# Will this change to a Trainium2 kernel pass its check?

The kernel runs 3 model parts in a row (gptneo, difft, gpt2xl) on the 8 cores of one Trainium2 chip. It is written with Tile and Bass and kept as a source tree under src/, which a build step joins into one file. The check builds it, runs it in the instruction-level simulator with the race detector on, and compares the outputs with a reference. The source before the change passes.

## The change

~~~diff
--- /dev/null
+++ b/src/common/chunks.py
@@ -0,0 +1,24 @@
+PARTS = {2048: ((12, 0), (4, 1536)), 1536: ((12, 0),), 1600: ((16, 0),)}
+def pieces(width, chunks):
+    out, at = [], 0
+    for n, first in PARTS[width]:
+        lo, hi = max(at, chunks.start), min(at + n, chunks.stop)
+        if lo < hi:
+            out.append((lo, hi, at, n, first))
+        at += n
+    return out
+def columns(rows, width, chunks):
+    p = width // sum(n for n, _ in PARTS[width])
+    for lo, hi, at, n, first in pieces(width, chunks):
+        yield lo, hi, rows[:, first : first + n * p].rearrange("t (p c) -> t c p", c=n)[:, lo - at : hi - at, :]
+def chunk(rows, width, c):
+    return next(columns(rows, width, range(c, c + 1)))[2][:, 0, :]
+def matrix(dst, src, width):
+    p = width // sum(n for n, _ in PARTS[width])
+    return [
+        (dst[:, lo:hi, :], src[first : first + n * p, :].rearrange("(p c) n -> p c n", c=n)) for lo, hi, _, n, first in pieces(width, range(0, 99))
+    ]
+def vector(dst, src, width):
+    p = width // sum(n for n, _ in PARTS[width])
+    return [(dst[:, lo:hi], src[first : first + n * p].rearrange("(p c) -> p c", c=n)) for lo, hi, _, n, first in pieces(width, range(0, 99))]
+
--- a/src/common/consts.py
+++ b/src/common/consts.py
@@ -41,31 +41,39 @@
     dve.tensor_copy(out=m.cb[:], in_=m.cst[:]).then_inc(s.cst_v, 1)
     for eng in (k.pe, k.act, k.pool):
         eng.wait_ge(s.cst_v, 2)
-    columns(k, 0, m.vrow0[:], [J["g_a"], J["b_a"]], m.vc1[:, :32])
+    for v in ("g_a", "b_a"):
+        landed(dve, k, J[v])
+    dve.tensor_copy(out=m.vc1[:, :32], in_=m.vb1[:, :32]).then_inc(s.cst_v, 1)
     for eng in (k.act, dve):
         eng.wait_ge(s.cst_v, 3)
 def vectors(k, at, n, i):
-    m = k.m
-    x = lambda *names: [J["x_" + v] for v in names]
-    calls = (
-        None, (m.vrow1, [J[v] for v in ("b_o", "g_m", "b_m", "b_down", "b_up")], m.vc1[:, 32:]), (m.vrow2, [J["d_g_a"], J["d_g_m"]], m.vc2[:]),
-        (m.lamr, [J["lam"]], m.lamc[:]), (m.vrow3, x("g_a", "b_a", "b_o", "g_m", "b_m", "b_down"), m.vc3[:]),
-        (m.vrow4, x("b_q", "b_k", "b_v", "b_up"), m.vc4[:]), (m.vrow5, x("b_last"), m.vc5[:]),
-    )
-    columns(k, i, calls[i][0][:], *calls[i][1:])
+    m, dve = k.m, k.dve
+    if i == 0:
+        x = [J["x_" + v] for v in ("g_a", "b_a", "b_o", "g_m", "b_m", "b_down")]
+        for j in (*(J[f"{v}{h}"] for v in ("b_o", "g_m", "b_m", "b_down") for h in range(2)), J["d_g_a"], J["d_g_m"], *x):
+            landed(dve, k, j)
+        dve.tensor_copy(out=m.vc1[:, 32:96], in_=m.vb1[:, 32:])
+        dve.tensor_copy(out=m.vc2[:], in_=m.vb2[:])
+        dve.tensor_copy(out=m.vc3[:], in_=m.vb3[:])
+        return
+    rows, names, out = (
+        (m.vrow1, ("b_up",), m.vc1[:, 96:]), (m.lamr, ("lam",), m.lamc[:]), (m.vrow4, ("x_b_q", "x_b_k", "x_b_v", "x_b_up"), m.vc4[:]),
+        (m.vrow5, ("x_b_last",), m.vc5[:]),
+    )[i - 1]
+    columns(k, i, rows[:], [J[v] for v in names], out)
 def settle(k, at, n):
     landed(k.dve, k, J["x_core"])
     k.dve.tensor_copy(out=k.m.selown[:], in_=k.m.x_core[:, : k.m.selown.shape[1]]).then_inc(k.s.cst_v, 1)
     for eng in (k.pe, k.act, k.pool, k.dve):
-        eng.wait_ge(k.s.cst_v, 10)
+        eng.wait_ge(k.s.cst_v, 8)
 def columns(k, i, rows, loaded, out):
     n, width = rows.shape
     for j in loaded:
         landed(k.pe, k, j)
-    if i:
+    if i > 1:
         k.pe.wait_ge(k.s.cst_v, 2 + i)
     ps = k.bank[7][:].bitcast(BF16)[:width, :n]
     k.pe.transpose(ps, rows, k.m.identb[:n, :n]).then_inc(k.s.cst_pe, 1)
-    k.dve.wait_ge(k.s.cst_pe, i + 1)
+    k.dve.wait_ge(k.s.cst_pe, i)
     k.dve.tensor_copy(out=out, in_=ps).then_inc(k.s.cst_v, 1)
 
--- a/src/common/own.py
+++ b/src/common/own.py
@@ -1,3 +1,4 @@
+from src.common.chunks import chunk
 from src.common.ctx import ACT, ALU, AX
 PE, DVE, NORM = 2, 10, 3
 TABLE = "natural_log_exp_and_others"
@@ -8,7 +9,8 @@
     if q >= 2:
         k.dve.wait_ge(sent, 16 * (q // 2))
     return h, sent
-def fold(k, e, rx, parts, sel, p, chunks, a, alone=False):
+def fold(k, e, rx, parts, sel, width, chunks, a, alone=False):
+    p = width // chunks
     pe, s = k.pe, k.s
     pe.wait_ge(*rx)
     if e:
@@ -17,7 +19,7 @@
     out = k.bank[7][:p, : chunks * n * a].rearrange("p (c t) -> p c t", c=chunks)
     for t, rows in enumerate(parts):
         for c in range(chunks):
-            last = pe.matmul(out[:, c, t * a : t * a + a], rows[:, c * p : c * p + p], sel, start=True, stop=True)
+            last = pe.matmul(out[:, c, t * a : t * a + a], chunk(rows, width, c), sel, start=True, stop=True)
     last.then_inc(s.ex_pe, PE if alone else 1)
     return out
 def add(k, e, out, psum, res, alone=False):
--- a/src/common/rows.py
+++ b/src/common/rows.py
@@ -1,4 +1,5 @@
 from src.common import exchange
+from src.common.chunks import columns
 from src.common.ctx import ACT, BF16, G
 def evacuate(k, n, out, width, after=()):
     b = n % G
@@ -32,7 +33,10 @@
             eng.wait_ge(*pair)
         eng.wait_ge(s.gfull[b], n // G + 1)
         copy = eng.tensor_copy if n % 2 else eng.copy
-        copy(out=out[:tok, c0 * p : (c0 + here) * p], in_=bank[:tok, : here * p]).then_inc(s.gfree[b], 1)
+        src = bank[:tok, : here * p].rearrange("t (c p) -> t c p", p=p)
+        for lo, hi, dst in columns(out[:tok, :], chunks * p, range(c0, c0 + here)):
+            last = copy(out=dst, in_=src[:, lo - c0 : hi - c0, :])
+        last.then_inc(s.gfree[b], 1)
         n += 1
     return n
 def publish(k, at, n, i, yT, e, dst):
--- a/src/difft/exchange.py
+++ b/src/difft/exchange.py
@@ -29,7 +29,7 @@
     m, s = k.m, k.s
     e, tok = E[f"p{g}"], tokens(g)
     x = m.res[:, :C, tok]
-    ps = own.fold(k, e, (getattr(s, f"a2a_p{g}"), exchange.SENDERS), recv(k, g), m.sel16, 128, C, A)
+    ps = own.fold(k, e, (getattr(s, f"a2a_p{g}"), exchange.SENDERS), recv(k, g), m.sel16, D, C, A)
     own.add(k, e, x, ps, m.y0T[:, :C, tok])
     own.sums(k, e, Q[f"p{g}"], x, 128, C, mean=False)
 def attn_norm(k, at, n, g, load):
@@ -38,6 +38,6 @@
     m, s = k.m, k.s
     e = E[f"e{g}"]
     t0, t1 = GROUPS[g][0] * A, (GROUPS[g][-1] + 1) * A
-    ps = own.fold(k, e, (getattr(s, f"a2a_e{g}"), exchange.SENDERS), recv(k, g), m.sel16, 128, C, A, alone=True)
+    ps = own.fold(k, e, (getattr(s, f"a2a_e{g}"), exchange.SENDERS), recv(k, g), m.sel16, D, C, A, alone=True)
     own.add(k, e, m.y1T[:, :, t0:t1], ps, m.res[:, :C, tokens(g)], alone=True)
 
--- a/src/difft/plan.py
+++ b/src/difft/plan.py
@@ -36,19 +36,20 @@
     return getattr(k.m, f"{name}_{2 - i % 2 if i else 0}")
 def small(k):
     i, m = k.ins, k.m
-    row = lambda name, at: Load("d_" + name, m.vrow2[at : at + C, :], i["difft_" + name].rearrange("(c p) -> c p", p=128))
-    return [row("g_a", 0), row("g_m", C), Load("lam", m.lamr[:], i["difft_lam"][:, :])]
-def matrix(k, name, p=128):
-    return k.ins["difft_w_" + name].rearrange("(c p) n -> p c n", p=p)
+    col = lambda name, at: Load("d_" + name, m.vb2[:, at : at + C], i["difft_" + name].rearrange("(p c) -> p c", c=C))
+    return [col("g_a", 0), col("g_m", C), Load("lam", m.lamr[:], i["difft_lam"][:, :])]
+def matrix(k, name):
+    return k.ins["difft_w_" + name].rearrange("(p c) n -> p c n", c=C)
 def attention_loads(k, gate):
     i, m = k.ins, k.m
+    gate = [*gate, (k.s.ag_h2, 16)]
     turn = lambda name, j, half: Load(f"{name}{half}", m.csr[:, j, :, half, :], i["difft_" + name].rearrange("(t p) f -> p t f", p=128), gate)
     return [
         turn("cos", 0, 0), turn("cos", 0, 1), turn("sin", 1, 0), turn("sin", 1, 1), Load("g_h", m.ghr[:], i["difft_g_h"][:].partition_broadcast(128), gate),
-        *(Load("d_w" + n, getattr(m, "d_w" + n)[:], matrix(k, n), gate) for n in "qkv"), Load("d_wo", m.d_wo[:], matrix(k, "o", E), gate),
+        *(Load("d_w" + n, getattr(m, "d_w" + n)[:], matrix(k, n), gate) for n in "qkv"), Load("d_wo", m.d_wo[:], k.ins["difft_w_o"].rearrange("(c p) n -> p c n", p=E), gate),
     ]
 def gate_loads(k, gate):
     return [Load("d_gate", k.m.d_gate[:], matrix(k, "mgate"), gate), Load("d_up", k.m.d_up[:], matrix(k, "mup"), gate)]
 def down_load(k, gate):
-    return [Load("d_dn", k.m.d_dn[:], matrix(k, "mdown"), [*gate, (k.s.ag_i2, 16)])]
+    return [Load("d_dn", k.m.d_dn[:], k.ins["difft_w_mdown"].rearrange("(c p) n -> p c n", p=128), [*gate, (k.s.ag_i2, 16)])]
 
--- a/src/gpt2xl/enter.py
+++ b/src/gpt2xl/enter.py
@@ -1,4 +1,5 @@
 from src.common import exchange, own, rows
+from src.common.chunks import chunk
 from src.common.ctx import ACT, ALU, G
 from src.gpt2xl.config import A, B, B_A, B_O, C, D, G_A, P
 from src.order import E
@@ -38,12 +39,12 @@
         pe.wait_ge(s.gfree[b], (n + half) // G)
         for j in range(8):
             c = half * 8 + j
-            last = pe.matmul(k.bank[b][:P, j * B : j * B + B], m.x3n[:, c * P : c * P + P], m.selx, start=True, stop=True)
+            last = pe.matmul(k.bank[b][:P, j * B : j * B + B], chunk(m.x3n[:], D, c), m.selx, start=True, stop=True)
         last.then_inc(s.gfull[b], 1)
     b = (n + 2) % G
     pe.wait_ge(s.gfree[b], (n + 2) // G)
     for c in range(C):
-        last = pe.matmul(k.bank[b][:P, c * A : c * A + A], m.x3[:, c * P : c * P + P], m.selown[:], start=True, stop=True)
+        last = pe.matmul(k.bank[b][:P, c * A : c * A + A], chunk(m.x3[:], D, c), m.selown[:], start=True, stop=True)
     last.then_inc(s.gfull[b], 1)
     cols = lambda first, n, w: m.vc3[:, first : first + n].unsqueeze(2).to_broadcast([P, n, w])
     for half in range(2):
--- a/src/gpt2xl/exchange.py
+++ b/src/gpt2xl/exchange.py
@@ -5,7 +5,7 @@
 def attn_out(k, at, n):
     m, s = k.m, k.s
     e, q, x = E["x0"], Q["x0"], m.x_own[:]
-    ps = own.fold(k, e, (s.a2a_x0, exchange.SENDERS), [m.x_recv[:]], m.sel6, P, C, A)
+    ps = own.fold(k, e, (s.a2a_x0, exchange.SENDERS), [m.x_recv[:]], m.sel6, D, C, A)
     own.add(k, e, x, ps, x)
     own.sums(k, e, q, x, P, C, mean=True)
     own.rstd(k, e, q, A, P, D, True, False)
@@ -18,7 +18,7 @@
 def fold_out(k, at, n):
     m, s = k.m, k.s
     e = E["x1"]
-    ps = own.fold(k, e, (s.a2a_x1, exchange.SENDERS), [m.x_recv[:]], m.sel6, P, C, A, alone=True)
+    ps = own.fold(k, e, (s.a2a_x1, exchange.SENDERS), [m.x_recv[:]], m.sel6, D, C, A, alone=True)
     k.dve.wait_ge(s.f_r, 1)
     own.add(k, e, m.y2T[:], ps, m.x_own[:], alone=True)
 
--- a/src/gpt2xl/plan.py
+++ b/src/gpt2xl/plan.py
@@ -37,7 +37,7 @@
     own = lambda v: vec(v)[bass.ds(k.pid * STEP, COLS)].rearrange("(c p) -> c p", p=128)
     return [
         Load("x_core", m.x_core[:], k.nc.inline_tensor(core_table(), name="core_table")[bass.ds(k.pid * 128, 128), :]),
-        *(Load("x_" + v, m.vrow3[j * C : j * C + C, :], vec(v).rearrange("(c p) -> c p", p=P)) for j, v in enumerate(("g_a", "b_a", "b_o", "g_m", "b_m", "b_down"))),
+        *(Load("x_" + v, m.vb3[:, j * C : j * C + C], vec(v).rearrange("(p c) -> p c", c=C)) for j, v in enumerate(("g_a", "b_a", "b_o", "g_m", "b_m", "b_down"))),
         *(Load("x_" + v, m.vrow4[2 * j : 2 * j + 2, :], own(v)) for j, v in enumerate(("b_q", "b_k", "b_v"))),
         Load("x_b_up", m.vrow4[6:VECS4, :], vec("b_up")[: HID - LAST].rearrange("(c p) -> c p", p=128)),
         Load("x_b_last", m.vrow5[:], vec("b_up")[HID - LAST :].rearrange("(c p) -> c p", c=1)),
@@ -48,7 +48,7 @@
 def tall(name, dst, src, gate):
     return [Load(name, dst[:96], src[:96], gate), Load(name + "_4", dst[96:], src[96:], gate)]
 def rows(k, name):
-    return k.ins["gpt2xl_w_" + name].rearrange("(c p) n -> p c n", p=P)
+    return k.ins["gpt2xl_w_" + name].rearrange("(p c) n -> p c n", c=C)
 def qkv_loads(k, gate):
     return [ld for n in "qkv" for ld in tall("x_w" + n, getattr(k.m, "x_w" + n)[:], rows(k, n)[:, :, bass.ds(k.pid * STEP, COLS)], gate)]
 def out_load(k, gate):
--- a/src/gptneo/exchange.py
+++ b/src/gptneo/exchange.py
@@ -16,7 +16,7 @@
     if e == 0:
         k.pe.wait_ge(s.res, 2)
         k.dve.wait_ge(s.res, 2)
-    ps = own.fold(k, e, (getattr(s, f"a2a_o{g}"), exchange.SENDERS), [m.recv[:, t, :] for t in GROUPS[g]], m.sel16, 128, C, A)
+    ps = own.fold(k, e, (getattr(s, f"a2a_o{g}"), exchange.SENDERS), [m.recv[:, t, :] for t in GROUPS[g]], m.sel16, D, C, A)
     own.add(k, e, x, ps, x)
     own.sums(k, e, q, x, 128, C, mean=True)
 def attn_norm(k, at, n, g, load):
--- a/src/gptneo/norm_in.py
+++ b/src/gptneo/norm_in.py
@@ -1,6 +1,6 @@
 from src.common.ctx import ACT, ALU, BF16, G
 from src.common.stream import landed
-from src.gptneo.config import B_A, G_A
+from src.gptneo.config import B_A, C, G_A
 from src.loads import J
 def stats(k, at, n, t):
     m, s, act, dve = k.m, k.s, k.act, k.dve
@@ -36,7 +36,7 @@
     bank = k.bank[b][:].bitcast(BF16)
     for j in range(8):
         c = half * 8 + j
-        last = pe.transpose(bank[:, j * 128 : j * 128 + 128], m.xn[:, c * 128 : c * 128 + 128], m.identb[:])
+        last = pe.transpose(bank[:, j * 128 : j * 128 + 128], m.xn[:].rearrange("t (p c) -> t c p", c=C)[:, c, :], m.identb[:])
     last.then_inc(s.gfull[b], 1)
     eng = k.dve if half else k.act
     eng.wait_ge(s.gfull[b], n // G + 1)
--- a/src/gptneo/out.py
+++ b/src/gptneo/out.py
@@ -1,12 +1,12 @@
 from src.common import exchange, own
-from src.gptneo.config import A, C, GROUPS
+from src.gptneo.config import A, C, D, GROUPS
 from src.gptneo.exchange import tokens
 from src.order import E
 def fold(k, g):
     m, s = k.m, k.s
     e = E[f"d{g}"]
     tok = tokens(g)
-    ps = own.fold(k, e, (getattr(s, f"a2a_d{g}"), exchange.SENDERS), [m.recv[:, t, :] for t in GROUPS[g]], m.sel16, 128, C, A)
+    ps = own.fold(k, e, (getattr(s, f"a2a_d{g}"), exchange.SENDERS), [m.recv[:, t, :] for t in GROUPS[g]], m.sel16, D, C, A)
     k.dve.wait_ge(s.res, 3 + g)
     own.add(k, e, m.y0T[:, :, tok], ps, m.res[:, :, tok])
 
--- a/src/gptneo/own_in.py
+++ b/src/gptneo/own_in.py
@@ -1,6 +1,7 @@
+from src.common.chunks import chunk
 from src.common.ctx import ALU, BF16
 from src.common.stream import landed
-from src.gptneo.config import A, B_O, C, T
+from src.gptneo.config import A, B_O, D, T
 from src.loads import J
 def load(k, at, n, half):
     m, s, pe, dve = k.m, k.s, k.pe, k.dve
@@ -12,7 +13,7 @@
     ps = k.bank[7][:].bitcast(BF16)[:, : 8 * T * A].rearrange("p (c t) -> p c t", c=8)
     for j in range(8):
         c = half * 8 + j
-        last = pe.transpose(ps[:, j, :], m.xrow[: T * A, c * 128 : c * 128 + 128], m.identb[: T * A, : T * A])
+        last = pe.transpose(ps[:, j, :], chunk(m.xrow[: T * A, :], D, c), m.identb[: T * A, : T * A])
     last.then_inc(s.res_pe, 1)
     dve.wait_ge(s.res_pe, half + 1)
     bias = m.vc1[:, B_O + half * 8 : B_O + half * 8 + 8].unsqueeze(2).to_broadcast([128, 8, T * A])
--- a/src/gptneo/plan.py
+++ b/src/gptneo/plan.py
@@ -1,9 +1,9 @@
 from concourse import bass
-from src.common import arena
+from src.common import arena, chunks
 from src.common.ctx import BF16, F32
 from src.common.stream import Load
-from src.gptneo.config import A, C, D, E, H, M, T, VECS
-VECTORS = ("g_a", "b_a", "b_o", "g_m", "b_m", "b_down", "b_up")
+from src.gptneo.config import A, C, D, E, H, M, T
+VECTORS = ("b_o", "g_m", "b_m", "b_down")
 def front(k, at):
     return arena.row(
         k, at,
@@ -20,20 +20,25 @@
     return arena.row(k, up, ("up", [128, C, M * 128], BF16)), arena.row(k, down, ("dn", [128, M, D], BF16))
 def loads(k, consts):
     i, m = k.ins, k.m
-    w = lambda name: i["gptneo_" + name].rearrange("(c p) n -> p c n", p=128)
-    x = i["gptneo_x"]
+    name = lambda v: i["gptneo_" + v]
+    x = name("x")
     xt = lambda t, gate=(): Load(f"x{t}", (m.xin0, m.xin1)[t % 2][:], x[t * 128 : t * 128 + 128, :], gate)
     read = lambda t: [(k.s.ln_v, 3 * t + 3)]
-    at = lambda j: m.vrow0[j * C : j * C + C, :] if j < 2 else m.vrow1[(j - 2) * C : min(j * C + C, VECS) - 2 * C, :]
-    vec = {v: Load(v, at(j), i["gptneo_" + v].rearrange("(c p) -> c p", p=128)) for j, v in enumerate(VECTORS)}
-    up = [Load(f"up{h}", m.up[:, 8 * h : 8 * h + 8, :], w("w_up")[:, 8 * h : 8 * h + 8, :]) for h in range(2)]
+    qkv = {v: Load(v, getattr(m, v)[:], name("w_" + v[1]).rearrange("(p c) n -> p c n", c=C)) for v in ("wq", "wk", "wv")}
     first = [
-        xt(0), *consts, vec["g_a"], vec["b_a"], Load("wq", m.wq[:], w("w_q")), xt(1), Load("wk", m.wk[:], w("w_k")), Load("wv", m.wv[:], w("w_v"))
+        xt(0), *consts, *(Load(v, m.vb1[:, j * C : j * C + C], name(v).rearrange("(p c) -> p c", c=C)) for j, v in enumerate(("g_a", "b_a"))),
+        qkv["wq"], xt(1), qkv["wk"], qkv["wv"],
     ]
+    vectors = [
+        Load(f"{v}{h}", dst, src) for j, v in enumerate(VECTORS, 2) for h, (dst, src) in enumerate(chunks.vector(m.vb1[:, j * C : j * C + C], name(v), D))
+    ]
+    up = [Load(f"up{h}", dst, src) for h, (dst, src) in enumerate(chunks.matrix(m.up[:], name("w_up"), D))]
+    down = name("w_down").rearrange("(c p) n -> p c n", p=128)
     rest = lambda small: [
         *(Load(f"own{t}", m.xrow[t * A : t * A + A, :], x[bass.ds(k.pid * A + t * 128, A), :]) for t in range(T)),
-        *(vec[v] for v in VECTORS[2:]), xt(2, read(0)), Load("wo", m.wo[:], w("w_o")), *small, xt(3, read(1)), *up, xt(4, read(2)),
-        *(Load(f"dn{h}", m.dn[:, 4 * h : 4 * h + 4, :], w("w_down")[:, 4 * h : 4 * h + 4, :], [(k.s.a2a_o0, 16)]) for h in range(2)),
+        xt(2, read(0)), Load("wo", m.wo[:], name("w_o").rearrange("(c p) n -> p c n", p=128)), *vectors,
+        Load("b_up", m.vrow1[:], name("b_up").rearrange("(c p) -> c p", p=128)), *small, xt(3, read(1)), *up, xt(4, read(2)),
+        *(Load(f"dn{h}", m.dn[:, 4 * h : 4 * h + 4, :], down[:, 4 * h : 4 * h + 4, :], [(k.s.a2a_o0, 16)]) for h in range(2)),
     ]
     return first, rest
 
--- a/src/layout.py
+++ b/src/layout.py
@@ -24,11 +24,10 @@
         ("res", [128, neo.C, neo.T * neo.A], F32), ("y0T", [128, neo.C, neo.T * neo.A], BF16),
     )
     recv = arena.row(k, part, ("part0", [128, 2, 2048], BF16), ("part1", [128, 2, 2048], BF16))
-    arena.row(k, part, ("cst", [128, consts.COLS], F32), ("vrow0", [32, 128], BF16))
+    arena.row(k, part, ("cst", [128, consts.COLS], F32), ("vb1", [128, neo.B_UP], BF16))
     arena.row(
         k, recv + 16384,
-        ("vrow1", [neo.VECS - 32, 128], BF16), ("vrow2", [dif.VECS, 128], BF16), ("lamr", [4, dif.E], BF16),
-        ("vrow3", [xl.VECS, xl.P], BF16), ("vrow4", [xl.VECS4, 128], BF16), ("vrow5", [1, xl.LAST], BF16),
+        ("vrow1", [neo.M, 128], BF16), ("vb2", [128, dif.VECS], BF16), ("lamr", [4, dif.E], BF16), ("vb3", [xl.P, xl.VECS], BF16), ("vrow4", [xl.VECS4, 128], BF16), ("vrow5", [1, xl.LAST], BF16),
     )
     gather = arena.row(k, recv, ("recv", [128, 5, 2048], BF16))
     arena.row(k, recv + 1024, ("d_recv", [128, 5, dif.D], BF16))
--- a/src/loads.py
+++ b/src/loads.py
@@ -1,6 +1,6 @@
 ORDER = (
-    "x0", "cst", "g_a", "b_a", "wq", "x1", "wk", "wv", "own0", "own1", "own2", "own3", "own4", "b_o", "g_m", "b_m", "b_down", "b_up",
-    "x2", "wo",
+    "x0", "cst", "g_a", "b_a", "wq", "x1", "wk", "wv", "own0", "own1", "own2", "own3", "own4", "x2", "wo",
+    "b_o0", "b_o1", "g_m0", "g_m1", "b_m0", "b_m1", "b_down0", "b_down1", "b_up",
     "d_g_a", "d_g_m", "lam", "x_core", "x_g_a", "x_b_a", "x_b_o", "x_g_m", "x_b_m", "x_b_down", "x_b_q", "x_b_k", "x_b_v", "x_b_up", "x_b_last",
     "x3", "up0", "up1", "x4", "dn0", "dn1",
     "cos0", "cos1", "sin0", "sin1", "g_h", "d_wq", "d_wk", "d_wv", "d_wo", "x_wq", "x_wq_4", "x_wk", "x_wk_4", "x_wv", "x_wv_4",
--- a/src/schedule.py
+++ b/src/schedule.py
@@ -52,8 +52,8 @@
             (attn.weights, t - 1), (qkv.values, t), (attn.mix, t - 1), (norm_in.turn, t + 1, 1), (oproj.tile, t - 1),
         ]
         if t == 2:
-            for i in range(1, 7):
-                steps.insert(2 * i, (consts.vectors, i))
+            for i in range(5):
+                steps.insert(2 * i + 2, (consts.vectors, i))
             steps.append((consts.settle,))
         if t == 3:
             steps.insert(3, (own_in.load, 0))
@@ -70,9 +70,9 @@
 def feed(k, at, n):
     up, down = (lambda g, j: (ffn.up, g, j)), (lambda g, u: (ffn.down, g, u))
     n = go(
-        k, at, n, (attn.scores, 4), (dprep.cut,), up(0, 0), (attn.weights, 4), up(0, 1), (exchange.attn_fold, 1), (attn.mix, 4), up(0, 2),
-        (exchange.attn_norm, 1, True), (oproj.tile, 4), (load, dplan.attention_loads, ("o", 4)), (load, xplan.qkv_loads, ("o", 4)), up(0, 3),
-        up(1, 0), up(1, 1), (exchange.attn_fold, 2), up(1, 2), (exchange.attn_norm, 2, True), up(1, 3), *(up(2, j) for j in range(4)),
+        k, at, n, (attn.scores, 4), (dprep.cut,), up(0, 0), (attn.weights, 4), (attn.mix, 4), (exchange.attn_fold, 1), (oproj.tile, 4),
+        (load, lambda k, end: dplan.attention_loads(k, end) + xplan.qkv_loads(k, end), ("o", 4)), (exchange.attn_norm, 1, True), up(0, 1), up(0, 2),
+        (exchange.attn_fold, 2), up(0, 3), (exchange.attn_norm, 2, True), *(up(1, j) for j in range(4)), *(up(2, j) for j in range(4)),
         (load, dplan.gate_loads, ("up", 2)),
     )
     return go(
@@ -91,11 +91,11 @@
         (dqkv.turn, 2, q), (dattn.weights, 2), (dqkv.values, 2), (dattn.out, 1), (doproj.tile, 1), (dattn.turn, 2), (dqkv.turn, 2, kk),
         (dattn.mix, 2), (dattn.scores, 3), (rows.publish, 0, k.m.y0T[:], E["d2"], k.y0s[:, :, :]), (dattn.weights, 3), (dattn.out, 2), (doproj.tile, 2),
         (dattn.turn, 3), up(0, 0), (own.fetch,), (dattn.mix, 3), up(0, 1), (dattn.out, 3), (doproj.tile, 3), (load, xplan.key_load, ("do", 3)),
-        up(0, 2), up(0, 3), *(down(0, u) for u in range(3)),
+        (dex.attn_fold, 1), up(0, 2), (dex.attn_norm, 1, True), up(0, 3), *(down(0, u) for u in range(3)),
     )
     n = go(
-        k, at, n, (dex.attn_fold, 1), (dex.attn_norm, 1, True), (dex.attn_fold, 2), (dex.attn_norm, 2, False), (dex.fold_out, 0), (xenter.send,),
-        up(1, 0), up(1, 1), (xenter.norm, True), up(1, 2), (xenter.pick,), up(1, 3), (xqkv.project,), (load, xplan.value_load, ("xq",)),
+        k, at, n, (dex.attn_fold, 2), (dex.attn_norm, 2, True), up(1, 0), (dex.fold_out, 0), (xenter.send,), up(1, 1), up(1, 2), (xenter.norm, True),
+        up(1, 3), (xenter.pick,), (xqkv.project,), (load, xplan.value_load, ("xq",)),
     )
     keys = lambda first: [(xkeys.turn, u) for u in range(first, first + 4)]
     return go(
~~~

## Review

The change rewrites the chunk layout of vectors and weights, moves constant tiles, reorders loads and renumbers semaphore counts. The first question is how src/common/consts.py counts cst_v and cst_pe before the change.

~~~text
$ cat -n src/common/consts.py | sed -n '1,75p'
1	import numpy as np
2	from concourse import mybir
3	from src.common.ctx import ALU, BF16, EPS
4	from src.common.stream import Load, landed
5	from src.loads import J
6	NEG = -1e30
7	IDENT, MASK_D, MASK_F, SEL16, ROT, SELX, SEL6, SUM, HSEL, COLS = 0, 128, 256, 384, 400, 496, 544, 552, 808, 810
8	def table():
9	    t = np.zeros((128, COLS), np.float32)
10	    i, j = np.arange(128)[:, None], np.arange(128)[None, :]
11	    t[:, IDENT : IDENT + 128] = i == j
12	    t[:, MASK_D : MASK_D + 128] = np.where(j > i, NEG, 0)
13	    t[:, MASK_F : MASK_F + 128] = np.where(j <= i, NEG, 0)
14	    t[:, SEL16 : SEL16 + 16] = i % 16 == np.arange(16)[None, :]
15	    for f in range(48):
16	        t[48 + f, ROT + f], t[f, ROT + 48 + f] = -1, 1
17	        t[2 * f + 1, SELX + f] = 1
18	    t[:, SEL6 : SEL6 + 6] = i % 6 == np.arange(6)[None, :]
19	    for half in range(2):
20	        t[:, SUM + 128 * half : SUM + 128 * half + 128] = (i % 64 == j % 64) & (j // 64 == half)
21	        t[:, HSEL + half] = np.arange(128) // 64 == half
22	    return t
23	def loads(k):
24	    return [Load("cst", k.m.cst[:], k.nc.inline_tensor(table(), name="cst_table")[:, :])]
25	def views(k):
26	    m = k.m
27	    m.identb, m.maskd, m.maskf = (m.cb[:, c : c + 128] for c in (IDENT, MASK_D, MASK_F))
28	    m.sel16 = m.cb[:, SEL16 : SEL16 + 16]
29	    m.rot = m.cb[:96, ROT : ROT + 96]
30	    m.selx, m.sel6 = m.cb[:, SELX : SELX + 48], m.cb[:48, SEL6 : SEL6 + 6]
31	    m.sumsel = [m.cb[:, SUM + 128 * half : SUM + 128 * half + 128] for half in range(2)]
32	def fill(k):
33	    k.dve.memset(k.m.ones[:], 1.0)
34	    k.dve.memset(k.m.eps[:], EPS).then_inc(k.s.cst_v, 1)
35	    k.act.wait_ge(k.s.cst_v, 1)
36	def build(k):
37	    m, s, dve = k.m, k.s, k.dve
38	    landed(dve, k, J["cst"])
39	    dve.tensor_copy(out=m.ident[:], in_=m.cst[:, IDENT : IDENT + 128])
40	    dve.tensor_copy(out=m.hsel[:], in_=m.cst[:, HSEL : HSEL + 2])
41	    dve.tensor_copy(out=m.cb[:], in_=m.cst[:]).then_inc(s.cst_v, 1)
42	    for eng in (k.pe, k.act, k.pool):
43	        eng.wait_ge(s.cst_v, 2)
44	    columns(k, 0, m.vrow0[:], [J["g_a"], J["b_a"]], m.vc1[:, :32])
45	    for eng in (k.act, dve):
46	        eng.wait_ge(s.cst_v, 3)
47	def vectors(k, at, n, i):
48	    m = k.m
49	    x = lambda *names: [J["x_" + v] for v in names]
50	    calls = (
51	        None, (m.vrow1, [J[v] for v in ("b_o", "g_m", "b_m", "b_down", "b_up")], m.vc1[:, 32:]), (m.vrow2, [J["d_g_a"], J["d_g_m"]], m.vc2[:]),
52	        (m.lamr, [J["lam"]], m.lamc[:]), (m.vrow3, x("g_a", "b_a", "b_o", "g_m", "b_m", "b_down"), m.vc3[:]),
53	        (m.vrow4, x("b_q", "b_k", "b_v", "b_up"), m.vc4[:]), (m.vrow5, x("b_last"), m.vc5[:]),
54	    )
55	    columns(k, i, calls[i][0][:], *calls[i][1:])
56	def settle(k, at, n):
57	    landed(k.dve, k, J["x_core"])
58	    k.dve.tensor_copy(out=k.m.selown[:], in_=k.m.x_core[:, : k.m.selown.shape[1]]).then_inc(k.s.cst_v, 1)
59	    for eng in (k.pe, k.act, k.pool, k.dve):
60	        eng.wait_ge(k.s.cst_v, 10)
61	def columns(k, i, rows, loaded, out):
62	    n, width = rows.shape
63	    for j in loaded:
64	        landed(k.pe, k, j)
65	    if i:
66	        k.pe.wait_ge(k.s.cst_v, 2 + i)
67	    ps = k.bank[7][:].bitcast(BF16)[:width, :n]
68	    k.pe.transpose(ps, rows, k.m.identb[:n, :n]).then_inc(k.s.cst_pe, 1)
69	    k.dve.wait_ge(k.s.cst_pe, i + 1)
70	    k.dve.tensor_copy(out=out, in_=ps).then_inc(k.s.cst_v, 1)
~~~

consts.py shows cst_v reaches 3 in build and 10 in settle. On memory placement the diff prints only a part of src/layout.py. This read asks where that file places cst, vrow1 and the tiles vrow0, vrow2 and vrow3, which the change replaces by vb1, vb2 and vb3.

~~~text
$ cat -n src/layout.py | sed -n '1,80p'
1	from src.common import arena, consts, sems
2	from src.common.ctx import BF16, F32
3	from src.difft import config as dif
4	from src.difft import plan as dplan
5	from src.gpt2xl import config as xl
6	from src.gpt2xl import plan as xplan
7	from src.gptneo import config as neo
8	from src.gptneo import plan as nplan
9	def take(k):
10	    sems.take(k)
11	    place(k)
12	    arena.banks(k)
13	    consts.views(k)
14	def place(k):
15	    k.base = (k.nc.sbuf_usable_end - k.nc.sbuf_bytes_remaining + 31) // 32 * 32
16	    part = arena.row(
17	        k, 0,
18	        ("cb", [128, consts.COLS], BF16), ("ident", [128, 128], F32), ("hsel", [128, 2], F32), ("ones", [128, 128], F32), ("eps", [128, 1], F32),
19	        ("vc1", [128, neo.VECS], F32), ("vc2", [128, dif.VECS], F32), ("vc3", [xl.P, xl.VECS], F32), ("vc4", [128, xl.VECS4], F32), ("vc5", [xl.LAST, 1], F32),
20	        ("lamc", [dif.E, 4], F32), ("lamp", [dif.E, 2], F32), ("lame", [128, 2], F32), ("cutv", [128, 2], F32),
21	        ("x_core", [128, 8], F32), ("selown", [128, xl.A], BF16), ("x3", [128, xl.D], BF16),
22	        ("ex_sq", [128, 512], F32), ("ex_ta", [128, 512], F32), ("ex_st", [128, 64], F32), ("ex_mm", [128, 64], F32),
23	        ("ex_var", [128, 32], F32), ("ex_ln", [128, 32], F32), ("ex_rs", [128, 32], F32), ("hown0", [128, 512], BF16), ("hown1", [128, 512], BF16),
24	        ("res", [128, neo.C, neo.T * neo.A], F32), ("y0T", [128, neo.C, neo.T * neo.A], BF16),
25	    )
26	    recv = arena.row(k, part, ("part0", [128, 2, 2048], BF16), ("part1", [128, 2, 2048], BF16))
27	    arena.row(k, part, ("cst", [128, consts.COLS], F32), ("vrow0", [32, 128], BF16))
28	    arena.row(
29	        k, recv + 16384,
30	        ("vrow1", [neo.VECS - 32, 128], BF16), ("vrow2", [dif.VECS, 128], BF16), ("lamr", [4, dif.E], BF16),
31	        ("vrow3", [xl.VECS, xl.P], BF16), ("vrow4", [xl.VECS4, 128], BF16), ("vrow5", [1, xl.LAST], BF16),
32	    )
33	    gather = arena.row(k, recv, ("recv", [128, 5, 2048], BF16))
34	    arena.row(k, recv + 1024, ("d_recv", [128, 5, dif.D], BF16))
35	    arena.row(k, recv + 16384, ("x_recv", [xl.B, xl.D], BF16))
36	    front = arena.row(
37	        k, gather, ("hT0", [128, 8, 16, 32], BF16), ("hT1", [128, 8, 16, 32], BF16), ("hT2", [128, 8, 16, 16], BF16), ("hid0", [128, 8, 2, 128], BF16)
38	    )
39	    arena.row(k, gather + 12288, ("xrow", [80, 2048], BF16))
40	    arena.row(k, gather + 4096, ("d_h0", [128, 8, 12, 16], BF16))
41	    arena.row(k, gather + 8192, ("d_h1", [128, 8, 12, 32], BF16))
42	    arena.row(k, gather + 16384, ("d_h2", [128, 8, 12, 16], BF16))
43	    arena.row(k, front - 4096, ("d_hid", [128, 4, 2, 128], BF16))
44	    up = nplan.front(k, front)
45	    qkv = dplan.attention(k, front)
46	    out = qkv + 24576
47	    down, end = nplan.ffn(k, up, up + 32768, out)
48	    dplan.extra(k, out + 6144)
49	    ends = [dplan.gates(k, up) - down, dplan.work(k, down) - end, xplan.matrices(k, front, qkv, out) - up, xplan.work(k, down + 12800) - end]
50	    print("layout", end, k.nc.sbuf_usable_end - k.base - end, ends)
51	    assert max(ends) <= 0
~~~

On the order of steps the diff prints only parts of src/schedule.py. This read asks how src/schedule.py orders constants, own_in, the feed-forward steps and the loads around the hunks that the change alters.

~~~text
$ cat -n src/schedule.py | sed -n '1,80p'
1	from src import layout, sections
2	from src.common import consts, own, rows, stream
3	from src.common.ctx import G
4	from src.difft import attn as dattn
5	from src.difft import exchange as dex
6	from src.difft import ffn as dffn
7	from src.difft import oproj as doproj
8	from src.difft import plan as dplan
9	from src.difft import prep as dprep
10	from src.difft import qkv as dqkv
11	from src.gpt2xl import attn as xattn
12	from src.gpt2xl import blocks as xblocks
13	from src.gpt2xl import enter as xenter
14	from src.gpt2xl import exchange as xex
15	from src.gpt2xl import keys as xkeys
16	from src.gpt2xl import plan as xplan
17	from src.gpt2xl import qkv as xqkv
18	from src.gptneo import attn, exchange, ffn, norm_in, oproj, own_in, plan, qkv
19	from src.gptneo import config as neo
20	from src.loads import J
21	from src.order import E
22	def run(k):
23	    layout.take(k)
24	    with sections.section(k):
25	        at = {}
26	        n = front(k, at)
27	        n = feed(k, at, n)
28	        n = difft(k, at, n)
29	        gpt2xl(k, at, n)
30	        sections.finish(k)
31	    sections.store(k)
32	def go(k, at, n, *steps):
33	    for step, *args in steps:
34	        after = step(k, at, n, *args)
35	        n = n if after is None else after
36	    return n
37	def load(k, at, n, make, *slots):
38	    stream.issue(k, J, make(k, *([(k.s.gfull[at[j] % G], at[j] // G + 1)] for j in slots)))
39	def front(k, at):
40	    first, rest = plan.loads(k, consts.loads(k))
41	    stream.issue(k, J, first)
42	    k.pid = k.sp.partition_id()
43	    stream.issue(k, J, rest(dplan.small(k) + xplan.small(k)))
44	    k.act.preload_act_table_set(own.TABLE)
45	    consts.fill(k)
46	    n = go(k, at, 0, (norm_in.stats, 0))
47	    consts.build(k)
48	    n = go(k, at, n, (norm_in.scale, 0), (norm_in.turn, 0, 0), (norm_in.turn, 0, 1))
49	    for t in range(neo.T):
50	        steps = [
51	            (norm_in.stats, t + 1), (qkv.queries, t), (attn.scores, t - 1), (norm_in.scale, t + 1), (qkv.keys, t), (norm_in.turn, t + 1, 0),
52	            (attn.weights, t - 1), (qkv.values, t), (attn.mix, t - 1), (norm_in.turn, t + 1, 1), (oproj.tile, t - 1),
53	        ]
54	        if t == 2:
55	            for i in range(1, 7):
56	                steps.insert(2 * i, (consts.vectors, i))
57	            steps.append((consts.settle,))
58	        if t == 3:
59	            steps.insert(3, (own_in.load, 0))
60	            steps.insert(8, (own_in.load, 1))
61	        steps = [s for s in steps if len(s) == 1 or s[0] is consts.vectors or 0 <= s[1] < neo.T]
62	        if t == 3:
63	            steps.insert(10, (exchange.attn_fold, 0))
64	        if t == 4:
65	            steps = [
66	                (qkv.queries, 4), (exchange.attn_norm, 0, False), (qkv.keys, 4), (attn.scores, 3), (qkv.values, 4), (attn.weights, 3), (attn.mix, 3), (oproj.tile, 3)
67	            ]
68	        n = go(k, at, n, *steps)
69	    return n
70	def feed(k, at, n):
71	    up, down = (lambda g, j: (ffn.up, g, j)), (lambda g, u: (ffn.down, g, u))
72	    n = go(
73	        k, at, n, (attn.scores, 4), (dprep.cut,), up(0, 0), (attn.weights, 4), up(0, 1), (exchange.attn_fold, 1), (attn.mix, 4), up(0, 2),
74	        (exchange.attn_norm, 1, True), (oproj.tile, 4), (load, dplan.attention_loads, ("o", 4)), (load, xplan.qkv_loads, ("o", 4)), up(0, 3),
75	        up(1, 0), up(1, 1), (exchange.attn_fold, 2), up(1, 2), (exchange.attn_norm, 2, True), up(1, 3), *(up(2, j) for j in range(4)),
76	        (load, dplan.gate_loads, ("up", 2)),
77	    )
78	    return go(
79	        k, at, n, down(0, 0), down(0, 1), (dprep.tables,), *(down(0, u) for u in range(2, 8)), *(down(1, u) for u in range(4)), (dex.enter_fold, 0),
80	        down(1, 4), down(1, 5), (dex.enter_norm, 0, True), down(1, 6), down(1, 7), *(down(2, u) for u in range(4)), (load, dplan.down_load, ("dn", 2)),
~~~

With the change, layout.py places vb1 beside cst at offset part, over part0. schedule.py shows oproj.tile follows attention from t equal to 1 and vectors runs at t equal to 2. This grep asks for the whole text of src/gptneo/oproj.py, to see where its output rows are written.

~~~text
$ grep -rnE . src/gptneo/oproj.py
1:from src.common import exchange, rows
2:from src.common.ctx import G
3:from src.common.stream import landed
4:from src.gptneo.config import GROUP_OF, GROUPS, H
5:from src.gptneo.exchange import send
6:from src.loads import J
7:from src.order import E
8:def tile(k, at, n, t):
9:    m, s, pe = k.m, k.s, k.pe
10:    g, nmix = GROUP_OF[t], at["mix", t]
11:    part = exchange.buffer(k, E[f"o{g}"])[0][:, t - GROUPS[g][0], :]
12:    after = exchange.free(k, E[f"o{g}"])
13:    mix = (m.mix0, m.mix1)[t % 2]
14:    pe.wait_ge(s.gfree[nmix % G], nmix // G + 1)
15:    if t == 0:
16:        landed(pe, k, J["wo"])
17:    for cb in range(4):
18:        b = (n + cb) % G
19:        pe.wait_ge(s.gfree[b], (n + cb) // G)
20:        for hh in range(H):
21:            last = pe.matmul(k.bank[b][:], mix[:, hh, :], m.wo[:, hh, cb * 512 : cb * 512 + 512], start=hh == 0, stop=hh == H - 1)
22:        last.then_inc(s.gfull[b], 1)
23:        rows.evacuate(k, n + cb, part[:, cb * 512 : cb * 512 + 512], 512, after)
24:    at["o", t] = n + 3
25:    if t == GROUPS[g][-1]:
26:        send(k, g, E[f"o{g}"], n + 3, getattr(s, f"a2a_o{g}"))
27:    return n + 4
~~~

The diff shows rows.py copying through columns, with one copy for each piece. This grep asks for the whole text of src/common/rows.py, for its engine, its waits and its output tiles.

~~~text
$ grep -rnE . src/common/rows.py
1:from src.common import exchange
2:from src.common.ctx import ACT, BF16, G
3:def evacuate(k, n, out, width, after=()):
4:    b = n % G
5:    eng = k.dve if n % 2 else k.act
6:    for sem, value in after:
7:        eng.wait_ge(sem, value)
8:    eng.wait_ge(k.s.gfull[b], n // G + 1)
9:    src = k.bank[b][: out.shape[0], :width]
10:    if n % 2:
11:        ins = eng.tensor_copy(out=out, in_=src)
12:    else:
13:        ins = eng.activation(out=out, in_=src, func=ACT.Copy)
14:    ins.then_inc(k.s.gfree[b], 1)
15:def complete(eng, k, n):
16:    for j in (n - 1, n):
17:        eng.wait_ge(k.s.gfree[j % G], j // G + 1)
18:def turn(k, n, yT, ready, out, after=()):
19:    pe, s = k.pe, k.s
20:    p, chunks, tok = yT.shape
21:    pe.wait_ge(*ready)
22:    for c0 in range(0, chunks, 8):
23:        b = n % G
24:        pe.wait_ge(s.gfree[b], n // G)
25:        bank = k.bank[b][:].bitcast(BF16)
26:        here = min(8, chunks - c0)
27:        for j in range(here):
28:            last = pe.transpose(bank[:tok, j * p : j * p + p], yT[:, c0 + j, :], k.m.identb[:p, :p])
29:        last.then_inc(s.gfull[b], 1)
30:        eng = k.dve if n % 2 else k.act
31:        for pair in after:
32:            eng.wait_ge(*pair)
33:        eng.wait_ge(s.gfull[b], n // G + 1)
34:        copy = eng.tensor_copy if n % 2 else eng.copy
35:        copy(out=out[:tok, c0 * p : (c0 + here) * p], in_=bank[:tok, : here * p]).then_inc(s.gfree[b], 1)
36:        n += 1
37:    return n
38:def publish(k, at, n, i, yT, e, dst):
39:    p, chunks, tok = yT.shape
40:    n = turn(k, n, yT, (k.s.ex_v, 10 * (e + 1)), k.m.yrow[:], [(k.s.txy, exchange.READ * i)] if i else [])
(46 lines in all)
~~~

oproj.py takes its output rows from exchange.buffer, with vb1 now lying over part0 while oproj.tile(0) writes at t equal to 1. The question is what buffer, free and gather do and on which engines.

~~~text
$ cat -n src/common/exchange.py | sed -n '1,60p'
1	SENDERS, READ = 16, 16
2	def buffer(k, x):
3	    return ((k.m.part0, k.s.tx0), (k.m.part1, k.s.tx1))[x % 2]
4	def free(k, x):
5	    return [(buffer(k, x)[1], READ * (x // 2))] if x >= 2 else []
6	def scatter_rows(k, src, dst, rx, read, a):
7	    free = "t d" if len(src.shape) == 3 else "d"
8	    k.pool.remote_dma_broadcast_einops(dst, src, rx, read, rearrange=f"R (S a) {free} -> S (R a) {free}", sizes={"a": a, "S": 8})
9	def gather(k, src, dst, rx, read):
10	    k.pool.remote_dma_broadcast_einops(dst, src, rx, read, repeat="R p f -> S p R f")
11	def gather_rows(k, src, dst, rx, read):
12	    k.pool.remote_dma_broadcast_einops(dst, src, rx, read, repeat="R p f -> S R p f")
~~~

oproj.py passes E of the group to buffer and takes slot t minus GROUPS[g][0]. This read asks for the value of E for o0 and how the other exchange numbers stand, since feed and difft steps are reordered.

~~~text
$ cat -n src/order.py | sed -n '1,40p'
1	ROWS = ("o0", "o1", "o2", "d0", "d1", "d2", "p0", "p1", "p2", "e0", "e1", "x0", "e2", "x1")
2	E = {name: i for i, name in enumerate(ROWS)}
3	Q = {name: i for i, name in enumerate(r for r in ROWS if r[0] != "e" and r != "x1")}
~~~

The vb1 tile is B_UP columns wide and part0 slots depend on GROUPS. The question is what src/gptneo/config.py gives for B_UP, GROUPS, GROUP_OF, C, M and VECS.

~~~text
$ cat -n src/gptneo/config.py | sed -n '1,40p'
1	from src.common.ctx import ALL
2	T, D, C = 5, 2048, 16
3	H, E = 2, 128
4	M = 8
5	A = 16
6	SCALE = 0.0884
7	GROUPS = ((0, 1), (2, 3), (4,))
8	GROUP_OF = (0, 0, 1, 1, 2)
9	SHARDS = {
10	    "gptneo_w_q": (None, ALL), "gptneo_w_k": (None, ALL), "gptneo_w_v": (None, ALL), "gptneo_w_o": (ALL, None),
11	    "gptneo_w_up": (None, ALL), "gptneo_b_up": (ALL,), "gptneo_w_down": (ALL, None),
12	}
13	G_A, B_A, B_O, G_M, B_M, B_DOWN, B_UP, VECS = 0, 16, 32, 48, 64, 80, 96, 104
~~~

layout.py calls arena.row at offset part for both the part0 row and the cst row. The question is how src/common/arena.py aligns entries and whether it keeps overlapping tiles apart or orders them.

~~~text
$ cat -n src/common/arena.py | sed -n '1,40p'
1	from src.common.ctx import F32
2	def place(k, name, shape, dtype, offset):
3	    size = 4 if dtype == F32 else 2
4	    for n in shape[1:]:
5	        size *= n
6	    t = k.nc.alloc_sbuf_tensor_at(name, list(shape), dtype, offset=k.base + offset)
7	    setattr(k.m, name, t)
8	    k.placed.append(t)
9	    return offset + (size + 31) // 32 * 32
10	def row(k, offset, *specs):
11	    for name, shape, dtype in specs:
12	        offset = place(k, name, shape, dtype, offset)
13	    return offset
14	def banks(k):
15	    k.bank = [k.nc.alloc_psum_tensor(f"bank{b}", [128, 512], F32) for b in range(8)]
16	def everything(k):
17	    return [t[:] for t in (*k.placed, *k.bank)]
~~~

The new feed order puts loads gated on ag_h2 ahead of attn_norm for groups 1 and 2. The question is which engine src/gptneo/exchange.py uses to send and gather, and where ag_h2 rises.

~~~text
$ cat -n src/gptneo/exchange.py | sed -n '1,50p'
1	from src.common import exchange, own, rows
2	from src.common.ctx import ALU
3	from src.gptneo.config import A, B_DOWN, B_M, C, D, G_M, GROUPS
4	from src.order import E, Q
5	def tokens(g):
6	    return slice(GROUPS[g][0] * A, (GROUPS[g][-1] + 1) * A)
7	def send(k, g, x, n, rx):
8	    rows.complete(k.pool, k, n)
9	    src, read = exchange.buffer(k, x)
10	    t0, nt = GROUPS[g][0], len(GROUPS[g])
11	    exchange.scatter_rows(k, src[:, :nt, :], k.m.recv[:, t0 : t0 + nt, :], rx, read, A)
12	def attn_fold(k, at, n, g):
13	    m, s = k.m, k.s
14	    e, q = E[f"o{g}"], Q[f"o{g}"]
15	    x = m.res[:, :, tokens(g)]
16	    if e == 0:
17	        k.pe.wait_ge(s.res, 2)
18	        k.dve.wait_ge(s.res, 2)
19	    ps = own.fold(k, e, (getattr(s, f"a2a_o{g}"), exchange.SENDERS), [m.recv[:, t, :] for t in GROUPS[g]], m.sel16, 128, C, A)
20	    own.add(k, e, x, ps, x)
21	    own.sums(k, e, q, x, 128, C, mean=True)
22	def attn_norm(k, at, n, g, load):
23	    m, s = k.m, k.s
24	    e, q = E[f"o{g}"], Q[f"o{g}"]
25	    x = m.res[:, :, tokens(g)]
26	    w = x.shape[2]
27	    own.rstd(k, e, q, w, 128, D, True, load)
28	    h, sent = own.buffer(k, q)
29	    own.apply(k, e, q, h[:, : C * w].rearrange("p (c t) -> p c t", c=C), x, 128, C, m.vc1[:, G_M : G_M + C], m.vc1[:, B_M : B_M + C], mean=True)
30	    bias = m.vc1[:, B_DOWN : B_DOWN + C].unsqueeze(2).to_broadcast([128, C, w])
31	    k.dve.tensor_tensor(out=x, in0=x, in1=bias, op=ALU.add).then_inc(s.res, 1)
32	    k.pool.wait_ge(s.ex_v, own.DVE * (e + 1))
33	    exchange.gather(k, h[:, : C * w], hT(k, g).rearrange("p r c t -> p r (c t)"), getattr(s, f"ag_h{g}"), sent)
34	def hT(k, g):
35	    return (k.m.hT0, k.m.hT1, k.m.hT2)[g][:]
~~~

E of o0 is 0, so buffer gives part0, and tile(0) overlaps vb1. This grep asks for the complete list of landed uses in src, to find any wait on loads 15 to 22 before tile(0).

~~~text
$ grep -rnE 'landed\(|\.ld\[' src
src/gptneo/own_in.py:9:            landed(pe, k, J[f"own{t}"])
src/gptneo/norm_in.py:8:    landed(dve, k, J[f"x{t}"])
src/gptneo/ffn.py:20:        landed(pe, k, J["up0"])
src/gptneo/ffn.py:21:        landed(pe, k, J["up1"])
src/gptneo/ffn.py:49:            landed(pe, k, J["dn0"])
src/gptneo/ffn.py:50:            landed(pe, k, J["dn1"])
src/gptneo/qkv.py:9:        landed(pe, k, J[("wq", "wk")[part]])
src/gptneo/qkv.py:43:        landed(pe, k, J["wv"])
src/gptneo/oproj.py:16:        landed(pe, k, J["wo"])
src/common/stream.py:9:            k.sp.wait_ge(k.s.ld[j % RING], 16 * (j // RING))
src/common/stream.py:12:        k.sp.dma_start(out=ld.dst, in_=ld.src).then_inc(k.s.ld[j % RING], 16)
src/common/stream.py:13:def landed(eng, k, j):
src/common/stream.py:14:    eng.wait_ge(k.s.ld[j % RING], 16 * (j // RING + 1))
src/common/consts.py:38:    landed(dve, k, J["cst"])
src/common/consts.py:57:    landed(k.dve, k, J["x_core"])
src/common/consts.py:64:        landed(k.pe, k, j)
src/difft/ffn.py:18:            landed(pe, k, J["d_gate"])
src/difft/ffn.py:19:            landed(pe, k, J["d_up"])
src/difft/ffn.py:49:            landed(pe, k, J["d_dn"])
src/difft/qkv.py:17:        landed(pe, k, J[("d_wq", "d_wk")[part]])
src/difft/qkv.py:48:        landed(pe, k, J["d_wv"])
src/difft/prep.py:24:        landed(pe, k, J[name])
src/difft/prep.py:33:    landed(dve, k, J["g_h"])
src/difft/oproj.py:17:        landed(pe, k, J["d_wo"])
src/gpt2xl/attn.py:86:    landed(pe, k, J["x_v"])
src/gpt2xl/qkv.py:12:        landed(pe, k, J["x_w" + "qkv"[part]])
src/gpt2xl/qkv.py:13:        landed(pe, k, J["x_w" + "qkv"[part] + "_4"])
src/gpt2xl/blocks.py:23:    landed(k.pe, k, J["x_wo"])
src/gpt2xl/blocks.py:30:    landed(pe, k, J["x_up"])
src/gpt2xl/blocks.py:31:    landed(pe, k, J["x_up_4"])
src/gpt2xl/blocks.py:56:        landed(k.pe, k, J[name])
src/gpt2xl/keys.py:10:        landed(pe, k, J["x_k"])
~~~

In this list and the diff, landed is called on loads 15 to 22 in consts.py alone, and norm_in calls it on the x tiles. This grep asks how src/sections.py wraps the schedule.

~~~text
$ grep -rnE . src/sections.py
1:from concourse import mybir
2:from src.common import arena
3:from src.common.ctx import BF16
4:TOKENS = ((640, 2048), (512, 1536), (48, 1600))
5:def section(k):
6:    s = k.s
7:    k.y0s, k.y1s, k.y2s = (k.nc.dram_tensor(f"y{i}s", [8, rows // 8, width], BF16) for i, (rows, width) in enumerate(TOKENS))
8:    done = {(y, 1): [t[:, :, :]] for y, t in ((s.y0, k.y0s), (s.y1, k.y1s), (s.y2, k.y2s))}
9:    done[s.fin, 4] = arena.everything(k)
10:    return k.tc.tile_critical(name="layers", done=done)
11:def finish(k):
12:    s = k.s
13:    for sem, uses in ((s.tx0, 7), (s.tx1, 7), (s.txh0, 5), (s.txh1, 5), (s.txy, 3), (s.txx, 1)):
14:        k.pool.wait_ge(sem, 16 * uses)
15:    for eng in (k.pe, k.act, k.dve, k.pool):
16:        eng.nop().then_inc(s.fin, 1)
17:def store(k):
18:    o, sp = k.outs, k.sp
19:    with k.tc.manual_schedule(engines={mybir.EngineType.SP}):
20:        _stores(k, o, sp)
21:def _stores(k, o, sp):
22:    for out, src, tiles in ((o[0], k.y0s, 5), (o[1], k.y1s, 4)):
23:        for t in range(tiles):
24:            rows = out[t * 128 : t * 128 + 128, :].rearrange("(s a) d -> s a d", s=8)
25:            sp.dma_start(out=rows, in_=src[:, t * 16 : t * 16 + 16, :], max_dma_last_dim=2048)
26:    sp.dma_start(out=o[2].rearrange("(s a) d -> s a d", s=8), in_=k.y2s[:, :, :])
~~~

The listings did not show every advance of n, so the engine for block 3 of oproj.tile(0) stays open between ACT and DVE. The sections file makes the steps one tile_critical body. Does the check report the loads into vb1?

## Verdict

1. The change enlarges the early vector tile: vb1 replaces vrow0 after cst at offset part and also takes b_o, g_m, b_m and b_down. Those loads formerly went to vrow1 at recv + 16384, away from part0.
2. arena.row rounds cst (810 × 4 = 3240 bytes) to 3264. vb1 has 96 × 2 = 192 bytes, so it ends at 3456. Columns 32 to 95 are bytes 3328 to 3455.
3. E["o0"] is 0, so oproj.tile(0) writes slot 0 of part0, which starts at part. Its block cb 3 holds columns 1536 to 2047, bytes 3072 to 4095, which cover them.
4. schedule.py runs oproj.tile(0) at t = 1. consts.vectors(0) waits for b_o0 to b_down1 at t = 2, in new ORDER positions 15 to 22. Before the writes of tile(0), x2 (13) and wo (14) are waited for; the landed list shows no earlier wait on the later loads. The body is tile_critical.
5. The evacuation write and the DMA writes are therefore unordered; DVE reads columns 32 to 95 of vb1 only at t = 2, a later step than tile(0). Before, build consumed vrow0 first.
6. Counts close: cst_v runs 3, then four columns, then settle at 8; cst_pe runs 1 to 4. SP issues loads here, while pool does the gathers, so the ag_h2 gate blocks no sender.
7. The memory under the moved feed loads stays open, with less weight. The unordered writes come out likely as a data race.

Forecast: data race.

## The check

~~~text
tile_stack_gptneo_difft_gpt2xl.py: 41 modules, 1760 lines
E   concourse.bass_interp.WorkerRaceCondition: Worker process crashed during simulation: 1 (exit code 1), 2 (exit code 1), 3 (exit code 1), 4 (exit code 1), 5 (exit code 1), 6 (exit code 1), 7 (exit code 1), 8 (exit code 1)
E   Worker 1 raised bass_rust.RaceCondition: Single-core race (core 0)
E   WRITE(timed_kernel/part0_122) without proper synchronization with prior op WRITE(timed_kernel/vb1_125) that updates ld3 to 32, but this WRITE only waited on ld3 >= 16. The prior op is SDMA packets on HWDGE queue of SP (qSPDynamicHW) engines 0,1,2,3,4,5,6,7,8,9,10,11,12,13,14,15 (#15 on engine 0).
E   Prior Instruction I-280 :  SP DMACopy wait:S[ld3]>=16 out=[dt.bfloat16@timed_kernel/vb1_125_set+32:[[96, 128], [1, 12]]] in=[dt.bfloat16@gptneo_b_o_set:[[12, 128], [1, 12]]] queue=qSPDynamicHW mode=Copy oob_is_err=True cce_op=AluOpType.bypass single_packet=False ant_dge_precooked=True  update:S[ld3]+=16 layer=timed_kernel
E   Current Instruction I-755 : ACT Activation wait:S[gfull2]>=4 out=[dt.bfloat16@timed_kernel/part0_122_set+1536:[[4096, 128], [1, 512]]] in=[dt.float32@bank2_set:[[512, 128], [1, 512]], 0, 1, 0] func=ActivationFunctionType.Copy  update:S[gfree2]++1 layer=timed_kernel
E   Prior WRITE AP: PhysicalAccessPattern(ap=[[96, 128], [1, 12]], offset=32, dtype=dt.bfloat16, dynamic_ap_info=None, memref='timed_kernel/vb1_125', memsetref='timed_kernel/vb1_125_set', shape_register=None, bass_ap=None)
E   Current WRITE AP: PhysicalAccessPattern(ap=[[4096, 128], [1, 512]], offset=1536, dtype=dt.bfloat16, dynamic_ap_info=None, memref='timed_kernel/part0_122', memsetref='timed_kernel/part0_122_set', shape_register=None, bass_ap=None)
E   Shadow view of prior WRITE:248
E   Shadow view of current WRITE:324
E   Prior Instruction Traceback:
E     File "test_sim_stack_gptneo_difft_gpt2xl.py", line 1161, in test_tile_stack_gptneo_difft_gpt2xl
E       _rtest()
E     File "test_sim_stack_gptneo_difft_gpt2xl.py", line 867, in test_tile_stack_gptneo_difft_gpt2xl
E       _ret = tile_stack_gptneo_difft_gpt2xl_kernel(tc, ins, outs)
E     File "src/main.py:9, in tile_stack_gptneo_difft_gpt2xl_kernel
E       schedule__run(common_ctx__Ctx(tc, ins, outs))
E     File "src/schedule.py:26, in schedule__run
E       n = schedule__front(k, at)
E     File "src/schedule.py:43, in schedule__front
E       common_stream__issue(k, loads__J, rest(difft_plan__small(k) + gpt2xl_plan__small(k)))
E     File "src/common/stream.py:12, in common_stream__issue
E       k.sp.dma_start(out=ld.dst, in_=ld.src).then_inc(k.s.ld[j % common_stream__RING], 16)
E   Current Instruction Traceback:
E     File "test_sim_stack_gptneo_difft_gpt2xl.py", line 1161, in test_tile_stack_gptneo_difft_gpt2xl
E       _rtest()
E     File "test_sim_stack_gptneo_difft_gpt2xl.py", line 867, in test_tile_stack_gptneo_difft_gpt2xl
E       _ret = tile_stack_gptneo_difft_gpt2xl_kernel(tc, ins, outs)
E     File "src/main.py:9, in tile_stack_gptneo_difft_gpt2xl_kernel
E       schedule__run(common_ctx__Ctx(tc, ins, outs))
E     File "src/schedule.py:26, in schedule__run
E       n = schedule__front(k, at)
E     File "src/schedule.py:68, in schedule__front
E       n = schedule__go(k, at, n, *steps)
E     File "src/schedule.py:34, in schedule__go
E       after = step(k, at, n, *args)
E     File "src/gptneo/oproj.py:23, in gptneo_oproj__tile
E       common_rows__evacuate(k, n + cb, part[:, cb * 512 : cb * 512 + 512], 512, after)
E     File "src/common/rows.py:14, in common_rows__evacuate
E       ins = eng.activation(out=out, in_=src, func=common_ctx__ACT.Copy)
E   caused by RuntimeError: in instruction I-755: OpDebugInfo(OpDebugInfoData { op_name: None, tensorizer_id: None, filename: Some("tile_stack_gptneo_difft_gpt2xl.py"), lineno: Some(600), bass_funcname: Some("common_rows__evacuate"), kernel_name: Some("test_tile_stack_gptneo_difft_gpt2xl:timed_kernel"), 
E   (The other workers' errors are in this exception's `raised`, and on stderr.)
1 failed
~~~

## Finding the cause

The check confirmed the race: the b_o load into vb1 at element 32 against the ACT write to part0 at element 1536. This grep asks for the vector tile lines as they now stand in src.

~~~text
$ grep -rnE 'vb1|vb2|vb3|vrow|recv \+ 16384|LAST|VECS4 =' src
src/gptneo/plan.py:29:        xt(0), *consts, *(Load(v, m.vb1[:, j * C : j * C + C], name(v).rearrange("(p c) -> p c", c=C)) for j, v in enumerate(("g_a", "b_a"))),
src/gptneo/plan.py:33:        Load(f"{v}{h}", dst, src) for j, v in enumerate(VECTORS, 2) for h, (dst, src) in enumerate(chunks.vector(m.vb1[:, j * C : j * C + C], name(v), D))
src/gptneo/plan.py:40:        Load("b_up", m.vrow1[:], name("b_up").rearrange("(c p) -> c p", p=128)), *small, xt(3, read(1)), *up, xt(4, read(2)),
src/common/consts.py:46:    dve.tensor_copy(out=m.vc1[:, :32], in_=m.vb1[:, :32]).then_inc(s.cst_v, 1)
src/common/consts.py:55:        dve.tensor_copy(out=m.vc1[:, 32:96], in_=m.vb1[:, 32:])
src/common/consts.py:56:        dve.tensor_copy(out=m.vc2[:], in_=m.vb2[:])
src/common/consts.py:57:        dve.tensor_copy(out=m.vc3[:], in_=m.vb3[:])
src/common/consts.py:60:        (m.vrow1, ("b_up",), m.vc1[:, 96:]), (m.lamr, ("lam",), m.lamc[:]), (m.vrow4, ("x_b_q", "x_b_k", "x_b_v", "x_b_up"), m.vc4[:]),
src/common/consts.py:61:        (m.vrow5, ("x_b_last",), m.vc5[:]),
src/difft/plan.py:39:    col = lambda name, at: Load("d_" + name, m.vb2[:, at : at + C], i["difft_" + name].rearrange("(p c) -> p c", c=C))
src/layout.py:19:        ("vc1", [128, neo.VECS], F32), ("vc2", [128, dif.VECS], F32), ("vc3", [xl.P, xl.VECS], F32), ("vc4", [128, xl.VECS4], F32), ("vc5", [xl.LAST, 1], F32),
src/layout.py:27:    arena.row(k, part, ("cst", [128, consts.COLS], F32), ("vb1", [128, neo.B_UP], BF16))
src/layout.py:29:        k, recv + 16384,
src/layout.py:30:        ("vrow1", [neo.M, 128], BF16), ("vb2", [128, dif.VECS], BF16), ("lamr", [4, dif.E], BF16), ("vb3", [xl.P, xl.VECS], BF16), ("vrow4", [xl.VECS4, 128], BF16), ("vrow5", [1, xl.LAST], BF16),
src/layout.py:34:    arena.row(k, recv + 16384, ("x_recv", [xl.B, xl.D], BF16))
src/gpt2xl/config.py:7:LAST = HID - 128 * (M - 1)
src/gpt2xl/config.py:13:B_QKV, B_UP, VECS4 = 0, 6, 12
src/gpt2xl/plan.py:6:from src.gpt2xl.config import A, B, C, COLS, D, E, H, HID, HP, LAST, M, P, STEP, VECS4
src/gpt2xl/plan.py:40:        *(Load("x_" + v, m.vb3[:, j * C : j * C + C], vec(v).rearrange("(p c) -> p c", c=C)) for j, v in enumerate(("g_a", "b_a", "b_o", "g_m", "b_m", "b_down"))),
src/gpt2xl/plan.py:41:        *(Load("x_" + v, m.vrow4[2 * j : 2 * j + 2, :], own(v)) for j, v in enumerate(("b_q", "b_k", "b_v"))),
src/gpt2xl/plan.py:42:        Load("x_b_up", m.vrow4[6:VECS4, :], vec("b_up")[: HID - LAST].rearrange("(c p) -> c p", p=128)),
src/gpt2xl/plan.py:43:        Load("x_b_last", m.vrow5[:], vec("b_up")[HID - LAST :].rearrange("(c p) -> c p", c=1)),
src/gpt2xl/plan.py:66:        Load("x_dn", k.m.x_dn[:, : M - 1, :], down[: HID - LAST, :].rearrange("(c p) n -> p c n", p=128), gate),
src/gpt2xl/plan.py:67:        Load("x_dl", k.m.x_dn[:LAST, M - 1, :], down[HID - LAST :, :], gate),
src/gpt2xl/blocks.py:4:from src.gpt2xl.config import A, B, B_UP, BLOCK, C, D, HP, LAST, M
src/gpt2xl/blocks.py:34:        w = 128 if c2 < M - 1 else LAST
src/gpt2xl/blocks.py:46:        out=m.x_pre[:LAST, full, :], in0=k.bank[b][:LAST, full * B : M * B], scalar1=m.vc5[:, 0:1], scalar2=None, op0=ALU.add
src/gpt2xl/blocks.py:51:    act.activation(out=m.x_hid[:LAST, full, :], in_=m.x_pre[:LAST, full, :], func=ACT.Gelu_apprx_tanh).then_inc(s.f_a, 1)
src/gpt2xl/blocks.py:58:    height = [128] * (M - 1) + [LAST]
~~~

This grep asks for sizes that the row at recv + 16384 needs: VECS, VECS4 and LAST in src/gpt2xl/config.py.

~~~text
$ grep -rnE 'VECS|LAST|\bE\b.* = |HID' src/gpt2xl/config.py
3:H, E, HP = 4, 64, 2
6:HID, M = 800, 7
7:LAST = HID - 128 * (M - 1)
12:G_A, B_A, B_O, G_M, B_M, B_DOWN, VECS = 0, 16, 32, 48, 64, 80, 96
13:B_QKV, B_UP, VECS4 = 0, 6, 12
~~~

The sizes from src/gpt2xl/config.py do not include lamr. This grep asks for E and VECS in src/difft/config.py, so that the bytes of the row at recv + 16384 can be summed.

~~~text
$ grep -rnE . src/difft/config.py
1:from src.common.ctx import ALL
2:T, D, C = 4, 1536, 12
3:H, E, V = 2, 96, 192
4:M = 4
5:A = 16
6:SCALE = 0.102062073
7:GROUPS = ((0,), (1, 2), (3,))
8:GROUP_OF = (0, 1, 1, 2)
9:MIX_GAIN, CUT = 0.4, 0.6
10:SHARDS = {
11:    **{f"difft_w_{n}": (None, ALL) for n in ("q", "k", "v", "mgate", "mup")},
12:    "difft_w_o": (ALL, None), "difft_w_mdown": (ALL, None),
13:}
14:G_A, G_M, VECS = 0, 12, 24
~~~

The layout grep showed vb1 at line 27 of src/layout.py after cst, over part0, and vb2 and vb3 in the row at recv + 16384. The configs showed LAST as 800 − 128 × 6 = 32 and E as 96. Does moving vb1 into that row remove the race?

The message names the ACT write of part0 at element 1536 (block 3 of oproj.tile at t = 1, src/common/rows.py line 14) against the earlier SP load of gptneo_b_o into vb1 column 32, which updates ld3 to 32 while ACT had only seen 16. Line 27 of src/layout.py, set by the change, puts vb1 at part + 3264 inside slot 0 of part0, and the four vectors b_o, g_m, b_m and b_down now land there instead of in vrow1. They are loaded after wo, and vectors(0) waits for them and reads them at t = 2, a later step than oproj.tile(0), which writes part0 at t = 1. Before, vrow0 held g_a and b_a, which build consumed first.

~~~diff
--- a/src/layout.py
+++ b/src/layout.py
@@ -24,10 +24,11 @@
         ("res", [128, neo.C, neo.T * neo.A], F32), ("y0T", [128, neo.C, neo.T * neo.A], BF16),
     )
     recv = arena.row(k, part, ("part0", [128, 2, 2048], BF16), ("part1", [128, 2, 2048], BF16))
-    arena.row(k, part, ("cst", [128, consts.COLS], F32), ("vb1", [128, neo.B_UP], BF16))
+    arena.row(k, part, ("cst", [128, consts.COLS], F32))
     arena.row(
         k, recv + 16384,
         ("vrow1", [neo.M, 128], BF16), ("vb2", [128, dif.VECS], BF16), ("lamr", [4, dif.E], BF16), ("vb3", [xl.P, xl.VECS], BF16), ("vrow4", [xl.VECS4, 128], BF16), ("vrow5", [1, xl.LAST], BF16),
+        ("vb1", [128, neo.B_UP], BF16),
     )
     gather = arena.row(k, recv, ("recv", [128, 5, 2048], BF16))
     arena.row(k, recv + 1024, ("d_recv", [128, 5, dif.D], BF16))
~~~

The race on vb1 and part0 should go away, because the row at recv + 16384 takes 256 + 64 + 192 + 192 + 256 + 64 + 192 = 1216 bytes of the 4096 in slot 4 of recv, which the o2 exchange fills after the vectors are read. The check likely passes.

~~~text
tile_stack_gptneo_difft_gpt2xl.py: 41 modules, 1761 lines
Relative error of output 0 in the simulator: 4.185e-03
Relative error of output 1 in the simulator: 6.020e-03
Relative error of output 2 in the simulator: 7.256e-03
1 passed
~~~

The fix was run again with one part left out at a time (lines of the changed kernel):
- src/layout.py:27: needed; without it: E   concourse._compat.FailWithoutRetryException: tile_critical(done=...) section critical_257_layers (traced at src/schedule.py:24): no instruction of the body reads or writes timed_kernel/vb1_125: na
- src/layout.py:31: needed; without it: E   AttributeError: 'types.SimpleNamespace' object has no attribute 'vb1'. Did you mean: 'vb2'?

## Why

In src/layout.py the changed kernel placed vb1 behind cst at offset part, inside slot 0 of part0. The change also loaded b_o, g_m, b_m and b_down there, which had gone to vrow1 at recv + 16384. The step oproj.tile(0) writes part0 at t = 1, while consts.vectors(0), which waits for these loads and reads their columns, comes at t = 2. The check raised RaceCondition: the ACT write of part0 at element 1536 had only waited on ld3 >= 16, whereas the b_o load into vb1 raises ld3 to 32. Moving vb1 alone to the row at recv + 16384 made the check pass.

In these runs the b_o load raced when its bytes lay in part0, which an earlier step than its waiting step writes, and held at recv + 16384, before the change and after the patch.

Read before the verdict: src/common/consts.py:1-75, src/layout.py:1-80, src/schedule.py:1-80, src/common/exchange.py:1-60, src/order.py:1-40, src/gptneo/config.py:1-40, src/common/arena.py:1-40, src/gptneo/exchange.py:1-50.
